# Will this change to a Trainium2 kernel pass its check?

The kernel runs 3 model parts in a row (starcoder3, gmlpb, pe) on the 8 cores of one Trainium2 chip. It is written with Tile and Bass and kept as a source tree under src/, which a build step joins into one file. The check builds it, runs it in the instruction-level simulator with the race detector on, and compares the outputs with a reference. The source before the change passes.

## The change

~~~diff
--- a/src/common/vectors.py
+++ b/src/common/vectors.py
@@ -1,7 +1,7 @@
 from src.common.clock import Count
 from src.common.kit import BF, F32
 TABLE = [
-    ("starcoder3_g_a", 24), ("starcoder3_b_a", 24), ("starcoder3_b_q", 3), ("starcoder3_b_k", 1), ("starcoder3_b_v", 1),
+    ("starcoder3_b_q", 3), ("starcoder3_b_k", 1), ("starcoder3_b_v", 1),
     ("starcoder3_g_m", 3), ("starcoder3_b_m", 3), ("starcoder3_b_up", 6),
     ("gmlpb_g_a0", 4), ("gmlpb_b_a0", 4), ("gmlpb_g_a1", 4), ("gmlpb_b_a1", 4), ("gmlpb_b_pos0", 4), ("gmlpb_b_pos1", 4),
     ("pe_g_a", 8), ("pe_b_a", 8), ("pe_b_q", 1), ("pe_b_k", 1), ("pe_b_v", 1), ("pe_g_m", 1), ("pe_b_m", 1), ("pe_b_up", 4),
@@ -14,7 +14,7 @@
     count = Count(s.tc, "vec_rows")
     for name, r in TABLE:
         v = s.ins[name].flatten() if len(s.ins[name].shape) > 1 else s.ins[name]
-        mark = count.add(s.act.e.dma_start(out=s.vec_rows[r0 : r0 + r, :], in_=v.rearrange("(r c) -> r c", c=128)), 16)
+        mark = count.add(s.sp.e.dma_start(out=s.vec_rows[r0 : r0 + r, :], in_=v.rearrange("(r c) -> r c", c=128)), 16)
         s.vec_at[name] = r0
         r0 += r
     s.vec_n = r0
--- a/src/star/first.py
+++ b/src/star/first.py
@@ -1,40 +1,39 @@
 from src.common.banks import half
-from src.common.clock import Count, Ring
-from src.common.kit import BF, F32, ALU, ACT, rows
+from src.common.clock import Ring
+from src.common.kit import BF, F32, ALU, ACT
 from src.common.plan import region
-from src.common.vectors import col
 from src.star.config import N, TILES, D
 def place(s):
     f, b, d = region(s, "F"), region(s, "B"), region(s, "D")
-    s.x = Ring([f.take(f"xin{i}", [128, D]) for i in range(3)])
-    s.xn = Ring([f.take(f"xn{i}", [128, 1024]) for i in range(3)])
+    s.x = Ring([f.take(f"xin{i}", [128, D]) for i in range(4)])
     s.wq = b.take("wq", [128, 24, 384])
     s.wkv = s.early.take("wkv", [128, 24, 4, 128])
     s.hT = (d.take("hTa", [128, 24, 384]), d.take("hTb", [128, 24, 256]))
     s.x80 = region(s, "D", 18432).take("x80", [80, D])
     s.ln_small = s.early.take("ln_small", [80, 48], F32)
     s.ln_all = s.early.take("ln_all", [128, TILES, 2], F32)
+    s.ga, s.ba = s.early.take("ga", [128, 24]), s.early.take("ba", [128, 24])
 def load_first(s):
-    s.m["x"], s.x_read = {}, {}
-    s.m["wq"], s.m["wkv"] = [], []
     x = s.ins[N + "x"]
     s.m["x80"] = [s.stream.load(s.x80[16 * i : 16 * i + 16, :], x[s.ds(s.pid["sp"] * 16 + 128 * i, 16), :]) for i in range(TILES)]
-    s.act.wait(*s.m["x80"])
+    s.m["x"], s.m["wq"], s.m["wkv"] = {}, [], []
     for t in range(3):
-        count = Count(s.tc, f"x_tile{t}")
-        s.m["x"][t] = count.add(s.act.e.dma_start(out=s.x.slots[t], in_=x[t * 128 : (t + 1) * 128, :]), 16)
+        _load_x(s, t)
 def load_rest(s):
-    s.sp.wait(s.m["ln_all"])
     _load_w(s, 0)
     _load_w(s, 1)
     for t in (3, 4):
-        s.m["x"][t] = s.stream.load(s.x.slots[t % 3], s.ins[N + "x"][t * 128 : (t + 1) * 128, :], s.x_read[t - 3])
+        _load_x(s, t)
         _load_w(s, t - 1)
+def _load_x(s, t):
+    i, slot, free = s.x.open()
+    s.m["x"][t] = (i, slot, s.stream.load(slot, s.ins[N + "x"][t * 128 : (t + 1) * 128, :], free))
 def _load_w(s, g):
     k = slice(6 * g, 6 * g + 6)
-    marks = [s.stream.load(s.wkv[:, k, 2 * i : 2 * i + 2, :], rows(s.ins[N + w])[:, k].rearrange("p k (g c) -> p k g c", g=2)) for i, w in enumerate(("w_k", "w_v"))]
+    by_partition = lambda n: s.ins[N + n].rearrange("(p k) n -> p k n", p=128)[:, k]
+    marks = [s.stream.load(s.wkv[:, k, 2 * i : 2 * i + 2, :], by_partition(w).rearrange("p k (g c) -> p k g c", g=2)) for i, w in enumerate(("w_k", "w_v"))]
     s.m["wkv"] += [marks] * 6
-    s.m["wq"] += [s.stream.load(s.wq[:, k], rows(s.ins[N + "w_q"])[:, k])] * 6
+    s.m["wq"] += [s.stream.load(s.wq[:, k], by_partition("w_q"))] * 6
 def stats(s):
     dve, act, sm = s.dve, s.act, s.ln_small
     dve.wait(s.m["x80"])
@@ -50,33 +49,34 @@
     s.m["ln_all"] = s.exchange.gather("ln", s.ln_all, sm[:, 36:38], "R (i p) c -> S (R p) i c", [ready], p=16)
     s.m["ln_read"] = s.exchange.read
 def finish(s, t):
-    dve, x = s.dve, s.x.slots[t % 3]
-    dve.wait(s.m["ln_all"], s.m["x"][t])
+    dve, (i, x, loaded) = s.dve, s.m["x"][t]
+    dve.wait(s.m["ln_all"], loaded)
     for piece in range(3):
-        i, xn = s.xn.take(dve)
-        mark = dve.mark(dve.e.tensor_scalar(xn, x[:, piece * 1024 : (piece + 1) * 1024], s.ln_all[:, t, 0:1], s.ln_all[:, t, 1:2], ALU.subtract, ALU.mult))
-        _turn(s, t, piece, i, xn, mark)
-    s.x_read[t] = [mark]
-def _turn(s, t, piece, i, xn, ready):
+        c = x[:, piece * 1024 : (piece + 1) * 1024]
+        mark = dve.mark(dve.e.tensor_scalar(c, c, s.ln_all[:, t, 0:1], s.ln_all[:, t, 1:2], ALU.subtract, ALU.mult))
+    for piece in range(3):
+        last = _turn(s, t, piece, x.rearrange("p (q k) -> p k q", k=24), mark)
+    s.x.give(i, last)
+def _turn(s, t, piece, x, ready):
     b, ps = s.turn_ring.take(s.pe)
     s.pe.wait(ready, s.m["ident"])
     for k in range(8):
-        last = s.pe.e.transpose(half(ps)[:, k * 128 : (k + 1) * 128], xn[:, k * 128 : (k + 1) * 128], s.c["ident"])
+        last = s.pe.e.transpose(half(ps)[:, k * 128 : (k + 1) * 128], x[:, piece * 8 + k], s.c["ident"])
     done = s.pe.mark(last)
-    s.xn.give(i, done)
     p, c = (0, t) if t < 3 else (1, t - 3)
     out = s.hT[p][:, piece * 8 : piece * 8 + 8, c * 128 : (c + 1) * 128]
-    clock = s.dve if piece == 2 and t < 3 else s.act
+    clock = s.dve if piece == 2 and t in (1, 2) else s.act
     clock.wait(done, s.m["x80_read"])
     src = half(ps).rearrange("p (k t) -> p k t", k=8)
     copied = clock.mark(clock.e.copy(out, src) if clock is s.act else clock.e.tensor_copy(out, src))
     s.turn_ring.give(b, copied)
     s.m["raw", p, piece, c] = copied
+    return done
 def gain(s, p, every=99):
     s.m["h", p] = []
     for k in range(24):
         e = s.dve if k % every == every - 1 else s.pool
-        e.wait(s.m["vec"], *(s.m["raw", p, k // 8, c] for c in range((3, 2)[p])))
+        e.wait(s.m["tables_raw"], *(s.m["raw", p, k // 8, c] for c in range((3, 2)[p])))
         h = s.hT[p][:, k]
-        s.m["h", p].append(e.mark(e.e.tensor_scalar(h, h, col(s, N + "g_a", k), col(s, N + "b_a", k), ALU.mult, ALU.add)))
+        s.m["h", p].append(e.mark(e.e.tensor_scalar(h, h, s.ga[:, k : k + 1], s.ba[:, k : k + 1], ALU.mult, ALU.add)))
 
--- a/src/star/order.py
+++ b/src/star/order.py
@@ -8,19 +8,20 @@
 def front(s):
     B = s.banks.ring
     s.m["eps"] = s.dve.mark(s.dve.e.memset(s.eps, 1e-5))
+    _small_loads(s)
     s.act.wait(s.m["eps"])
     s.act.e.activation(s.ln_small[:, 47:48], s.eps[:80], ACT.Sqrt)
     first.load_first(s)
-    _small_loads(s)
+    vectors.load(s)
     consts.build(s)
     s.turn_ring = B(5, 6, 7)
     first.stats(s)
     for raw, o in zip(s.raw_tables, (s.cos, s.sin)):
         s.m["tables"] = rope.table(s, raw, s.m["tables_raw"], 5, 64, True, s.wide, s.turn_ring, o)
+    for t in range(3):
+        first.finish(s, t)
     vectors.turn(s, s.turn_ring)
     qkv.scale_bias(s)
-    for t in range(3):
-        first.finish(s, t)
     first.load_rest(s)
     first.gain(s, 0)
     accs = [B(j).take(s.pe) for j in range(4)]
@@ -59,9 +60,10 @@
     s.attention = units
 def _small_loads(s):
     raw = Count(s.tc, "tables_raw")
+    for t, n in ((s.ga, "g_a"), (s.ba, "b_a")):
+        raw.add(s.act.e.dma_start(out=t, in_=s.ins[N + n].rearrange("(p k) -> p k", p=128)), 16)
     for t, n in zip(s.raw_tables, ("cos", "sin")):
         s.m["tables_raw"] = raw.add(s.act.e.dma_start(out=t, in_=s.ins[N + n].rearrange("(t p) w -> p t w", p=128)), 16)
-    vectors.load(s)
 def _units(s):
     for u in range(18):
         if u < 15:
~~~

## Review

The diff moves x tile loads to s.stream, drops the xn ring, normalises in place and permutes k. Its old lines showed xn slots guarded by the xn ring and x slots by x_read marks of the tensor_scalar. This look asks how Ring.open, take and give and Count keep their marks.

~~~text
$ cat -n src/common/clock.py | sed -n '1,41p'
1	class Count:
2	    def __init__(self, tc, name):
3	        self.name, self.sem, self.n = name, tc.alloc_semaphore(name), 0
4	    def add(self, ins, by=1):
5	        ins.then_inc(self.sem, by)
6	        return self.expect(by)
7	    def expect(self, by):
8	        self.n += by
9	        return (self, self.n)
10	class Clock(Count):
11	    def __init__(self, tc, engine, name):
12	        super().__init__(tc, name)
13	        self.e, self.seen = engine, {}
14	    def wait(self, *marks):
15	        for mark in marks:
16	            if mark is None:
17	                continue
18	            if isinstance(mark, list):
19	                self.wait(*mark)
20	                continue
21	            count, n = mark
22	            if self.seen.get(count.name, 0) < n:
23	                self.e.wait_ge(count.sem, n)
24	                self.seen[count.name] = n
25	    def mark(self, ins):
26	        return self.add(ins)
27	class Ring:
28	    def __init__(self, slots):
29	        self.slots, self.credit, self.n = slots, [[] for _ in slots], 0
30	    def take(self, clock):
31	        i, slot, marks = self.open()
32	        clock.wait(*marks)
33	        return i, slot
34	    def open(self):
35	        i = self.n % len(self.slots)
36	        self.n += 1
37	        marks, self.credit[i] = self.credit[i], None
38	        assert marks is not None, "the slot's last readers come later in the program"
39	        return i, self.slots[i], marks
40	    def give(self, i, *marks):
41	        self.credit[i] = [*(self.credit[i] or []), *marks]
~~~

The diff shows that weights and x80 go through s.stream.load, and now the x tiles too. This look asks which queue the stream uses, how many semaphores it holds, and how its waits are formed.

~~~text
$ cat -n src/common/stream.py | sed -n '1,20p'
1	from src.common.clock import Count
2	RING = 10
3	class Stream:
4	    def __init__(self, tc, sp):
5	        self.sp, self.n = sp, 0
6	        self.lanes = [Count(tc, f"lane{i}") for i in range(RING)]
7	        self.last = [None] * RING
8	    def load(self, out, in_, after=()):
9	        lane = self.n % RING
10	        self.sp.wait(self.last[lane], *after)
11	        mark = self.lanes[lane].add(self.sp.e.dma_start(out=out, in_=in_), 16)
12	        self.last[lane] = mark
13	        self.n += 1
14	        return mark
15	    def slices(self, out, in_, step, after=()):
16	        marks, total = [], out.shape[1]
17	        for k in range(0, total, step):
18	            n = min(step, total - k)
19	            marks += [self.load(out[:, k : k + n], in_[:, k : k + n], after)] * n
20	        return marks
~~~

The diff reorders front in order.py. This look asks how front, the small loads and the later phases stand in the unchanged file, on which engines.

~~~text
$ cat -n src/star/order.py | sed -n '1,70p'
1	from src.common import consts, rope, vectors
2	from src.common.clock import Count
3	from src.common.kit import ACT
4	from src.gmlp import plan as gplan
5	from src.pe import plan as eplan
6	from src.star import attend, down, first, norm2, out, qkv, up
7	from src.star.config import N
8	def front(s):
9	    B = s.banks.ring
10	    s.m["eps"] = s.dve.mark(s.dve.e.memset(s.eps, 1e-5))
11	    s.act.wait(s.m["eps"])
12	    s.act.e.activation(s.ln_small[:, 47:48], s.eps[:80], ACT.Sqrt)
13	    first.load_first(s)
14	    _small_loads(s)
15	    consts.build(s)
16	    s.turn_ring = B(5, 6, 7)
17	    first.stats(s)
18	    for raw, o in zip(s.raw_tables, (s.cos, s.sin)):
19	        s.m["tables"] = rope.table(s, raw, s.m["tables_raw"], 5, 64, True, s.wide, s.turn_ring, o)
20	    vectors.turn(s, s.turn_ring)
21	    qkv.scale_bias(s)
22	    for t in range(3):
23	        first.finish(s, t)
24	    first.load_rest(s)
25	    first.gain(s, 0)
26	    accs = [B(j).take(s.pe) for j in range(4)]
27	    for k in range(24):
28	        if k % 6 == 0:
29	            qkv.own_weights(s, k // 6)
30	        qkv.chunk(s, 0, k, accs)
31	        if k == 3:
32	            first.finish(s, 3)
33	        if k == 9:
34	            first.finish(s, 4)
35	    s.m["rows_gone"] = [(s.dve, s.dve.n), (s.pe, s.pe.n)]
36	    first.gain(s, 1, 4)
37	    qkv.send_kv(s, 0, *accs[3], B(3))
38	    for j in range(3):
39	        qkv.evacuate(s, 0, j, *accs[j], B(j))
40	        qkv.rotate(s, 0, j, s.turn_ring)
41	    accs = B(0, 1)
42	    s.score_ring, s.flip_ring, s.mix_ring = B(2, 3, 4), B(5, 6), B(7)
43	    qkv.send_kv(s, 1, *qkv.block(s, 1, None, accs), accs)
44	    out.load(s, s.pid["sp"])
45	    up.load(s, [s.m["tables"], s.m["ln_read"], *s.m["rows_gone"], s.m["acc", 0, 2], s.m["kv", 1]])
46	    qkv.receive_kv(s, 0)
47	    qkv.rotate(s, 0, None, s.flip_ring)
48	    qkv.turn_v(s, (0, 1, 2), s.flip_ring)
49	    units = _units(s)
50	    for j in range(3):
51	        acc = qkv.block(s, 1, j, accs)
52	        qkv.evacuate(s, 1, j, *acc, accs)
53	        qkv.rotate(s, 1, j, s.flip_ring)
54	        for _ in range(3):
55	            next(units)
56	    qkv.receive_kv(s, 1)
57	    qkv.rotate(s, 1, None, s.flip_ring)
58	    qkv.turn_v(s, (3, 4), s.flip_ring)
59	    s.attention = units
60	def _small_loads(s):
61	    raw = Count(s.tc, "tables_raw")
62	    for t, n in zip(s.raw_tables, ("cos", "sin")):
63	        s.m["tables_raw"] = raw.add(s.act.e.dma_start(out=t, in_=s.ins[N + n].rearrange("(t p) w -> p t w", p=128)), 16)
64	    vectors.load(s)
65	def _units(s):
66	    for u in range(18):
67	        if u < 15:
68	            attend.scores(s, u, s.score_ring)
69	            attend.soften(s, u, s.score_ring)
70	        if u >= 3 and u % 3 == 2:
~~~

The first.py place function takes from regions F, B and D and from s.early. This look asks where each region starts and ends in SBUF bytes.

~~~text
$ cat -n src/common/plan.py | sed -n '1,14p'
1	from src.common.arena import Region
2	from src.common.kit import KB
3	SPANS = {
4	    "G": (0, 30),
5	    "A": (30, 66),
6	    "B": (66, 102),
7	    "C": (102, 120),
8	    "D": (120, 150),
9	    "E": (150, 180),
10	    "F": (180, 206),
11	}
12	def region(s, span, first=0, last=None):
13	    a, b = SPANS[span]
14	    return Region(s.arena, a * KB + first, a * KB + last if last else b * KB)
~~~

The change drops three xn slots, adds a fourth xin slot and takes ga and ba from s.early. This look asks how the arena places tiles and whether it refuses overflow.

~~~text
$ cat -n src/common/arena.py | sed -n '1,33p'
1	from src.common.kit import BF, F32, KB
2	SBUF_BYTES = 206 * KB
3	WIDTH = {BF: 2, F32: 4}
4	class Arena:
5	    def __init__(self, nc, stack):
6	        self.nc, self.placed, self.names = nc, [], set()
7	        self.start = (nc.sbuf_base + 31) // 32 * 32
8	        self.slab = stack.enter_context(nc.sbuf_tensor("slab", [128, SBUF_BYTES // 2], BF))
9	        assert nc.sbuf_base >= self.start + SBUF_BYTES
10	        self.banks = [stack.enter_context(nc.psum_tensor(f"bank{i}", [128, 512], F32)) for i in range(8)]
11	    def at(self, name, byte, shape, dtype=BF):
12	        n = WIDTH[dtype]
13	        for s in shape[1:]:
14	            n *= s
15	        assert byte % 32 == 0 and byte + n <= SBUF_BYTES, (name, byte, n)
16	        assert name not in self.names, name
17	        self.names.add(name)
18	        t = self.nc.alloc_sbuf_tensor_at(name, list(shape), dtype, offset=self.start + byte)
19	        self.placed.append(t)
20	        return t[tuple(slice(None) for _ in shape)]
21	class Region:
22	    def __init__(self, arena, first, last):
23	        self.arena, self.first, self.last, self.at_ = arena, first, last, first
24	    def take(self, name, shape, dtype=BF):
25	        n = WIDTH[dtype]
26	        for s in shape[1:]:
27	            n *= s
28	        t = self.arena.at(name, self.at_, shape, dtype)
29	        self.at_ += (n + 31) // 32 * 32
30	        assert self.at_ <= self.last, (name, self.at_, self.last)
31	        return t
32	    def reset(self):
33	        self.at_ = self.first
~~~

clock.py, stream.py and arena.py showed marks, ten lanes on sp, and byte offsets refused past a region's end. Hazards: slots in F, ga and ba in s.early, the lost wait on ln_all, the k order, scalar dtype. plan.py lines 3 to 11 put F at 180 to 206 KB, B at 66 to 102 and D at 120 to 150. This look asks which files take memory from each region.

~~~text
$ grep -rnE 'region\(|Region\(|\.at\(|reset\(\)' src
src/pe/plan.py:7:    f, a, c, b = region(s, "F"), region(s, "A"), region(s, "C", 6144), region(s, "B")
src/pe/plan.py:24:    s.elm = region(s, "E", 28672).take("elm", [48, D])
src/pe/plan.py:25:    s.ebo = region(s, "F", 24 * 1024 + 1536).take("ebo", [1, 128])
src/pe/plan.py:28:    g = region(s, "G", 2304, 4864)
src/pe/plan.py:31:    q = region(s, "G", s.xown_byte, s.xown_byte + 4096)
src/pe/plan.py:32:    r = region(s, "G", s.xown_byte + 8192, s.q_byte)
src/schedule.py:31:    g = s.g = region(s, "G")
src/schedule.py:36:    early = s.early = region(s, "A")
src/common/arena.py:28:        t = self.arena.at(name, self.at_, shape, dtype)
src/common/plan.py:12:def region(s, span, first=0, last=None):
src/common/plan.py:14:    return Region(s.arena, a * KB + first, a * KB + last if last else b * KB)
src/gmlp/plan.py:5:    f, c, a = region(s, "F"), region(s, "C", 6144), region(s, "A")
src/gmlp/plan.py:8:    d = region(s, "D")
src/gmlp/plan.py:10:    old = region(s, "G", s.xown_byte)
src/gmlp/plan.py:19:    s.rows_a, s.rows_c = d.take("rows_a", [128, 1024]), region(s, "D", 28672).take("rows_c", [128, 1024])
src/star/down.py:7:    s.wd = region(s, "B").take("wd", [128, 6, D])
src/star/down.py:8:    e = region(s, "E")
src/star/down.py:10:    s.bd80 = region(s, "E").take("bd80", [80, D])
src/star/down.py:11:    s.part = [region(s, "E", 10240).take("part0", [128, TILES, 512]), one, e.take("part2", [128, TILES, 1536])]
src/star/down.py:13:    s.red = [region(s, "E", at).take("red0", [80, 512]), region(s, "E", at + 1024).take("red1", [80, 1024])]
src/star/down.py:14:    s.y0 = region(s, "C").take("y0", [80, D])
src/star/down.py:15:    s.got = region(s, "D").take("got", [80, 8, 1536])
src/star/first.py:8:    f, b, d = region(s, "F"), region(s, "B"), region(s, "D")
src/star/first.py:14:    s.x80 = region(s, "D", 18432).take("x80", [80, D])
src/star/norm2.py:9:    t = region(s, "G", 2304, 2304 + 2560)
src/star/norm2.py:15:    d = region(s, "D")
src/star/up.py:6:    s.wu = region(s, "A").take("wu", [128, 24, 768])
src/star/up.py:7:    q = region(s, "G", s.q_byte)
src/star/attend.py:7:    f = region(s, "F")
src/star/attend.py:11:    e = region(s, "E")
src/star/qkv.py:14:    s.x2s = region(s, "G", at).take("x2s", [80, 8, 384])
src/star/qkv.py:15:    c = region(s, "B", 18432)
src/star/out.py:6:    c, g = region(s, "C"), s.g
src/star/out.py:11:    tail = region(s, "F", 24 * 1024)
~~~

order.py lines 21 to 30 call qkv.scale_bias, own_weights and chunk. This look asks how they index wq, wkv and hT by k, and what they wait for.

~~~text
$ cat -n src/star/qkv.py | sed -n '1,60p'
1	from src.common import rope
2	from src.common.banks import half
3	from src.common.clock import Ring
4	from src.common.kit import F32, ALU, ACT
5	from src.common.plan import region
6	from src.common.vectors import col
7	from src.star.config import N, SCALE, T, PASSES
8	def place(s):
9	    g = s.g
10	    s.q, s.k, s.vT, s.v = (g.take(n, sh) for n, sh in (("q", [128, 3, T]), ("k", [128, T]), ("vT", [128, T]), ("v", [128, 5, 128])))
11	    at = g.at_ - g.first
12	    s.rope_s = Ring([g.take(f"rope_s{i}", [128, 384]) for i in range(4)])
13	    s.rope_a, s.rope_b = (Ring([g.take(f"rope_{n}{i}", [128, 384]) for i in range(2)]) for n in "ab")
14	    s.x2s = region(s, "G", at).take("x2s", [80, 8, 384])
15	    c = region(s, "B", 18432)
16	    s.wkv_own = c.take("wkv_own", [128, 24, 4, 16])
17	    s.kv_own = [c.take(f"kv_own{p}", [128, n // 2]) for p, (_, n) in enumerate(PASSES)]
18	    s.kv_all = [c.take(f"kv_all{p}", [128, 8, n // 2]) for p, (_, n) in enumerate(PASSES)]
19	def own_weights(s, g):
20	    k = slice(6 * g, 6 * g + 6)
21	    s.dve.wait(*s.m["wkv"][6 * g])
22	    s.m["wkv_own"] = [*s.m.get("wkv_own", []), *[s.dve.mark(s.dve.e.tensor_copy(s.wkv_own[:, k], s.wkv[:, k, :, s.ds(s.pid["dve"] * 16, 16)]))] * 6]
23	def _kv(s, p, k, ps):
24	    n = PASSES[p][1] // 2
25	    w = s.wkv_own[:, k].rearrange("p a c -> p (a c)")
26	    for h in range(2):
27	        last = s.pe.e.matmul(ps[64 * h : 64 * h + 64, :n], lhsT=w, rhs=s.hT[p][:, k, h * n : (h + 1) * n], start=k == 0, stop=k == 23)
28	    return last
29	def chunk(s, p, k, accs):
30	    pe = s.pe
31	    pe.wait(s.m["h", p][k], s.m["wkv_own"][k], s.m["wq"][k])
32	    n = PASSES[p][1]
33	    last = _kv(s, p, k, accs[3][1])
34	    if k == 23:
35	        s.m["kv", p] = pe.mark(last)
36	    for j in range(3):
37	        last = pe.e.matmul(accs[j][1][:, :n], lhsT=s.wq[:, k, j * 128 : (j + 1) * 128], rhs=s.hT[p][:, k], start=k == 0, stop=k == 23)
38	        if k == 23:
39	            s.m["acc", p, j] = pe.mark(last)
40	def block(s, p, j, ring):
41	    pe = s.pe
42	    n = PASSES[p][1]
43	    i, ps = ring.take(pe)
44	    for k in range(24):
45	        pe.wait(s.m["h", p][k])
46	        if j is None:
47	            last = _kv(s, p, k, ps)
48	        else:
49	            last = pe.e.matmul(ps[:, :n], lhsT=s.wq[:, k, j * 128 : (j + 1) * 128], rhs=s.hT[p][:, k], start=k == 0, stop=k == 23)
50	    s.m[("kv", p) if j is None else ("acc", p, j)] = pe.mark(last)
51	    return i, ps
52	def send_kv(s, p, i, ps, ring):
53	    n = PASSES[p][1] // 2
54	    s.dve.wait(s.m["kv", p])
55	    mark = s.dve.mark(s.dve.e.tensor_copy(s.kv_own[p], ps[:, :n]))
56	    ring.give(i, mark)
57	    s.m["kv_all", p] = s.exchange.gather(f"kv{p}", s.kv_all[p], s.kv_own[p], "R (b p) t -> S (R p) b t", [mark], p=16)
58	    s.m["kv_read", p] = s.exchange.read
59	def receive_kv(s, p):
60	    act, (t0, n) = s.act, PASSES[p]
~~~

order.py showed front as the opening of the star part. This look asks what runs before and after front, and what places tiles in which order.

~~~text
$ cat -n src/schedule.py | sed -n '1,65p'
1	from contextlib import ExitStack
2	from src.common import consts, vectors
3	from src.common.banks import Banks
4	from src.common.clock import Ring
5	from src.common.kit import F32
6	from src.common.plan import region
7	from src.common.state import State
8	from src.gmlp import order as gmlp
9	from src.gmlp import plan as gplan
10	from src.pe import order as pe
11	from src.pe import plan as eplan
12	from src.star import attend, down, first, norm2, out, qkv, up
13	from src.star import order as star
14	def run(tc, ins, outs):
15	    with ExitStack() as stack:
16	        s = State(tc, ins, stack)
17	        s.banks = Banks(s.arena)
18	        nc = tc.nc
19	        s.pid = {n: e.partition_id() for n, e in (("sp", nc.sync), ("pool", nc.gpsimd), ("dve", nc.vector), ("act", nc.scalar))}
20	        place(s)
21	        done = {}
22	        with tc.tile_critical(name="all", done=done):
23	            star.front(s)
24	            star.back(s)
25	            gmlp.run(s)
26	            pe.run(s)
27	            finish(s, done)
28	        with tc.If(s.pid["sp"] == 0):
29	            store(tc.nc, s, outs)
30	def place(s):
31	    g = s.g = region(s, "G")
32	    consts.place(s, g)
33	    vectors.place(s, g)
34	    s.cos, s.sin = g.take("cos", [128, 640]), g.take("sin", [128, 640])
35	    s.eps, s.bq_scaled = g.take("eps", [128, 1], F32), g.take("bq_scaled", [128, 3], F32)
36	    early = s.early = region(s, "A")
37	    s.wide = Ring([early.take(f"wide{i}", [128, 5, 128]) for i in range(2)])
38	    s.raw_tables = [early.take(n + "_raw", [128, 5, 64]) for n in ("cos", "sin")]
39	    first.place(s)
40	    out.place(s)
41	    norm2.place(s)
42	    s.q_byte = g.at_ - g.first
43	    qkv.place(s)
44	    up.place(s)
45	    attend.place(s)
46	    down.place(s)
47	    gplan.place(s)
48	    eplan.place(s)
49	def finish(s, done):
50	    s.pool.wait(*s.exchange.last, *s.exchange.reads)
51	    s.pool.mark(s.pool.e.nop())
52	    shown = {"all2": s.all2, "out1": s.out1, **{("all0", g): t for g, t in enumerate(s.all0)}}
53	    for key, t in shown.items():
54	        count, n = s.m[key]
55	        done[count.sem, n] = [t[:, :]]
56	    rest = [t[:] for t in s.arena.placed]
57	    for e in (s.pe, s.act, s.dve, s.pool):
58	        done[e.sem, e.n] = []
59	    done[s.act.sem, s.act.n] = rest + [b[:] for b in s.arena.banks]
60	def store(nc, s, outs):
61	    for g, (f, n) in enumerate(down.GROUPS):
62	        nc.sync.dma_start(out=outs[0][:, f * 512 : (f + n) * 512], in_=s.all0[g][:, :])
63	        if g == 0:
64	            nc.sync.dma_start(out=outs[1], in_=s.out1[:, :])
65	    nc.sync.dma_start(out=outs[2], in_=s.all2[:, :])
~~~

schedule.py showed front running first and places in G and A; chunk pairs wq, wkv and hT by k. Open hazards: wu over ga and ba, F tiles after x. The region list put wu at the start of A, where s.early also begins, so ga and ba may lie under it. This look asks whether up.load passes the wait list of order.py line 45 to each load.

~~~text
$ cat -n src/star/up.py | sed -n '1,23p'
1	from src.common.kit import ACT, rows
2	from src.common.plan import region
3	from src.common.vectors import col
4	from src.star.config import N, CHUNKS, T
5	def place(s):
6	    s.wu = region(s, "A").take("wu", [128, 24, 768])
7	    q = region(s, "G", s.q_byte)
8	    s.hid = q.take("hid", [128, 6, T])
9	def load(s, after):
10	    s.m["wu"] = s.stream.slices(s.wu, rows(s.ins[N + "w_up"]), 4, after)
11	def block(s, c, m, ring):
12	    f, n = CHUNKS[c]
13	    t0, w = f * 128, n * 128
14	    pe, act = s.pe, s.act
15	    b, ps = ring.take(pe)
16	    pe.wait(*(s.m["h2", t] for t in range(f, f + n)))
17	    for k in range(24):
18	        pe.wait(s.m["wu"][k])
19	        last = pe.e.matmul(ps[:, :w], lhsT=s.wu[:, k, m * 128 : (m + 1) * 128], rhs=s.h2[c][:, k // 3, k % 3], start=k == 0, stop=k == 23)
20	    done = pe.mark(last)
21	    act.wait(done)
22	    s.m["hid", c] = act.mark(act.e.activation(s.hid[:, m, t0 : t0 + w], ps[:, :w], ACT.Gelu_apprx_tanh, bias=col(s, N + "b_up", m), scale=1.0))
23	    ring.give(b, s.m["hid", c])
~~~

attend.py line 7 takes tiles from F, where the x slots lie and where PE now reads them directly. This look asks who writes those tiles first and after which waits.

~~~text
$ cat -n src/star/attend.py | sed -n '1,60p'
1	from src.common import softmax
2	from src.common.clock import Ring
3	from src.common.plan import region
4	from src.star.config import TILES
5	UNITS = [(t, h) for t in range(TILES) for h in range(3)]
6	def place(s):
7	    f = region(s, "F")
8	    s.soft = softmax.rings(f, "sm", 512)
9	    s.pT = Ring([f.take(f"pT{i}", [128, 4, 3, 128]) for i in range(2)])
10	    s.mix = [f.take(f"mix{t}", [128, 3, 128]) for t in range(TILES)]
11	    e = region(s, "E")
12	    s.mixall = [e.take(f"mixall{t}", [128, 8, 3, 128]) for t in range(TILES)]
13	    s.m["mix_read"] = []
14	def span(t):
15	    first = 0 if t < 4 else 1
16	    return first, t + 1 - first
17	def scores(s, u, ring):
18	    t, h = UNITS[u]
19	    r0, nb = span(t)
20	    n, pe = nb * 128, s.pe
21	    b, ps = ring.take(pe)
22	    need = [s.m["qk", p, j] for p in range(1 if t < 3 else 2) for j in (None, h)]
23	    pe.wait(*need, s.m["diag"], s.m["edge"], s.m["ident"])
24	    pe.e.matmul(ps[:, :n], lhsT=s.q[:, h, t * 128 : (t + 1) * 128], rhs=s.k[:, r0 * 128 : r0 * 128 + n], start=True, stop=False)
25	    if t >= 3:
26	        pe.e.matmul(ps[:, :128], lhsT=s.c["ident"], rhs=s.c["edge"], start=False, stop=False)
27	    last = pe.e.matmul(ps[:, n - 128 : n], lhsT=s.c["ident"], rhs=s.c["diag"], start=False, stop=True)
28	    s.m["s", u] = (b, ps, n, pe.mark(last))
29	def soften(s, u, ring):
30	    b, ps, n, mark = s.m["s", u]
31	    if u == 0:
32	        for e in (s.dve, s.act):
33	            e.wait(s.m["rows_gone"])
34	    s.m["p", u] = softmax.rows(s, b, ps, n, mark, ring, s.soft, s.dve)
35	def turn(s, u, ring):
36	    t, h = UNITS[u]
37	    clock = s.dve if u % 2 and t < 3 else s.act
38	    if h == 0:
39	        s.pT_now, s.m["pT"] = s.pT.open(), []
40	    i, pT, credit = s.pT_now
41	    clock.wait(*credit)
42	    nb = span(t)[1]
43	    s.m["pT"].append(softmax.turn(s, *s.m["p", u], nb, pT[:, :nb, h], ring, clock, s.soft))
44	def product(s, t, ring):
45	    r0, nb = span(t)
46	    pe = s.pe
47	    slot, pT, _ = s.pT_now
48	    b, ps = ring.take(pe)
49	    pe.wait(*s.m["pT"], *(s.m["v", r0 + k] for k in range(nb)))
50	    for k in range(nb):
51	        last = pe.e.matmul(ps[:, :384], lhsT=s.v[:, r0 + k], rhs=pT[:, k], start=k == 0, stop=k == nb - 1)
52	    done = pe.mark(last)
53	    s.pT.give(slot, done)
54	    s.dve.wait(done)
55	    mark = s.dve.mark(s.dve.e.tensor_copy(s.mix[t], ps[:, :384].rearrange("p (h t) -> p h t", h=3)))
56	    ring.give(b, mark)
57	    s.m["mix", t] = mark
58	def send(s, t):
59	    s.m["mixall", t] = s.exchange.gather(f"mix{t}", s.mixall[t], s.mix[t], "R p h t -> S p R h t", [s.m["mix", t]])
60	    s.m["mix_read"].append(s.exchange.read)
~~~

gain now hands ga and ba, taken without dtype and so BF by arena.py line 24, as scalar operands to tensor_scalar. This look asks which lines in docs/ state a dtype rule for the scalar operands of tensor_scalar or a per-partition scalar.

~~~text
$ grep -rnE 'tensor_scalar|[Pp]er-partition scalar|scalar operand' docs
(library or docs, not printed)
~~~

The grep pointed to 02-vector-engine.md lines 20 to 32. This look asks what the chip page says on the dtype of the two scalar slots.

~~~text
$ cat -n docs/trainium-docs/engines/02-vector-engine.md | sed -n '10,60p'
(library or docs, not printed)
~~~

The vector page allows a two-byte per-partition scalar on Vector and GpSimd if both slots share its dtype, and ga and ba do. What does the check return?

## Verdict

1. The change sends x and vector loads through sp, normalises x in place, turns it strided, and reads g_a and b_a from BF tiles ga and ba.
2. Memory: F holds four slots of 3072*2 = 6144 bytes, 24576 together, ending where out.py line 11 starts its tail. A holds 2560+1280+24576+192+64+64+64 = 28800 of 36864 bytes.
3. Slot reuse: the x tile 4 load waits on finish(0)'s last transpose through Ring.open and give. Attention tiles over F wait rows_gone on dve and act (attend.py 31-34); it includes pe.n after finish(4).
4. wu (up.py 6) covers ga and ba. up.load waits kv 1; block waits every h of pass 1 (qkv.py 44-50), so pool and dve reads precede it.
5. gain waits tables_raw at its full count of 4*16 = 64, so ga and ba are loaded.
6. Queues: x tile 4 needs finish(0), which waits for an earlier x load, ln_all, ident and a turn_ring bank. No cycle was found. The dropped ln_all wait guarded no shared bytes: wq and wkv have no earlier owner.
7. Values: hT row p of block k is channel 24p+k; wq, wkv, ga and ba use the same split.
8. Weightiest risk: BF scalars. 02-vector-engine.md 21-26 allows them when both match. Strided transpose acceptance was not read; it stays open but likely harmless.

Forecast: passes.

## The check

~~~text
tile_stack_starcoder3_gmlpb_pe.py: 39 modules, 1595 lines
Relative error of output 0 in the simulator: 5.284e-03
Relative error of output 1 in the simulator: 7.829e-03
Relative error of output 2 in the simulator: 8.529e-03
1 passed
~~~

## What the pass rests on

The check passed, with relative errors between 5.284e-03 and 8.529e-03. The in-place scheme makes PE the last reader of an x slot. With the slot freed on the dve mark instead, does the race detector report the tile 4 load against the transposes?

In first.py, finish frees an x slot with last, the PE mark of the third piece's transposes, and _load_x passes that credit to the sp load of tile 4 into slot 0. PE now reads the slot itself, so the old dve mark is too early. With mark given instead, sp waits for the normalising writes and not for the transposes of tile 0. The load uses lane 8, last used by a weight load, which orders nothing with PE. The DMA write and the PE reads of xin0 should then be a race.

~~~diff
--- a/src/star/first.py
+++ b/src/star/first.py
@@ -56,7 +56,7 @@
         mark = dve.mark(dve.e.tensor_scalar(c, c, s.ln_all[:, t, 0:1], s.ln_all[:, t, 1:2], ALU.subtract, ALU.mult))
     for piece in range(3):
         last = _turn(s, t, piece, x.rearrange("p (q k) -> p k q", k=24), mark)
-    s.x.give(i, last)
+    s.x.give(i, mark)
 def _turn(s, t, piece, x, ready):
     b, ps = s.turn_ring.take(s.pe)
     s.pe.wait(ready, s.m["ident"])
~~~

The build should succeed and the simulator's race detector should stop the run with RaceCondition on xin0, between the sp queue's DMA write of tile 4 and a PE transpose that reads tile 0.

~~~text
tile_stack_starcoder3_gmlpb_pe.py: 39 modules, 1595 lines
E   concourse.bass_interp.WorkerRaceCondition: Worker process crashed during simulation: 1 (exit code 1), 3 (exit code 1), 5 (exit code 1), 7 (exit code 1), 8 (exit code 1)
E   Worker 1 raised bass_rust.RaceCondition: Single-core race (core 0)
E   WRITE(timed_kernel/xin0_118) without proper synchronization with prior op READ(timed_kernel/xin0_118) which is PE instruction #11, but this WRITE is only synchronized with PE instructions through #10. The current op is SDMA packets on HWDGE queue of SP (qSPDynamicHW) engines 0,1,2,3,4,5,6,7,8,9,10,11,12,13,14,15 (#38 on engine 0).
E   Prior Instruction I-398 :  PE Matmult wait:S[dve]>=13 out=[dt.bfloat16@bank7_set:[[1024, 128], [1, 128]]] in=[dt.bfloat16@timed_kernel/ident_102_set:[[128, 128], [1, 128]], dt.bfloat16@timed_kernel/xin0_118_set:[[3072, 128], [24, 128]]] start_tensor_calc=True stop_tensor_calc=True is_transpose=True tile_size=(128, 128) tile_position=(0, 0)  layer=timed_kernel
E   Current Instruction I-530 :  SP DMACopy wait:S[dve]>=13 out=[dt.bfloat16@timed_kernel/xin0_118_set:[[3072, 128], [1, 3072]]] in=[dt.bfloat16@starcoder3_x_set+1572864:[[3072, 128], [1, 3072]]] queue=qSPDynamicHW mode=Copy oob_is_err=True cce_op=AluOpType.bypass single_packet=False ant_dge_precooked=True  update:S[lane8]+=16 layer=timed_kernel
E   Prior READ AP: PhysicalAccessPattern(ap=[[3072, 128], [24, 128]], offset=0, dtype=dt.bfloat16, dynamic_ap_info=None, memref='timed_kernel/xin0_118', memsetref='timed_kernel/xin0_118_set', shape_register=None, bass_ap=None)
E   Current WRITE AP: PhysicalAccessPattern(ap=[[3072, 128], [1, 3072]], offset=0, dtype=dt.bfloat16, dynamic_ap_info=None, memref='timed_kernel/xin0_118', memsetref='timed_kernel/xin0_118_set', shape_register=None, bass_ap=None)
E   Shadow view of prior READ:115
E   Shadow view of current WRITE:23
E   Prior Instruction Traceback:
E     File "test_sim_stack_starcoder3_gmlpb_pe.py", line 1161, in test_tile_stack_starcoder3_gmlpb_pe
E       _rtest()
E     File "test_sim_stack_starcoder3_gmlpb_pe.py", line 867, in test_tile_stack_starcoder3_gmlpb_pe
E       _ret = tile_stack_starcoder3_gmlpb_pe_kernel(tc, ins, outs)
E     File "src/main.py:17, in tile_stack_starcoder3_gmlpb_pe_kernel
E       schedule__run(tc, {k: whole(v) for k, v in ins.items()}, [whole(o) for o in outs])
E     File "src/schedule.py:23, in schedule__run
E       star_order__front(s)
E     File "src/star/order.py:22, in star_order__front
E       star_first__finish(s, t)
E     File "src/star/first.py:58, in star_first__finish
E       last = star_first___turn(s, t, piece, x.rearrange("p (q k) -> p k q", k=24), mark)
E     File "src/star/first.py:64, in star_first___turn
E       last = s.pe.e.transpose(common_banks__half(ps)[:, k * 128 : (k + 1) * 128], x[:, piece * 8 + k], s.c["ident"])
E   Current Instruction Traceback:
E     File "test_sim_stack_starcoder3_gmlpb_pe.py", line 1161, in test_tile_stack_starcoder3_gmlpb_pe
E       _rtest()
E     File "test_sim_stack_starcoder3_gmlpb_pe.py", line 867, in test_tile_stack_starcoder3_gmlpb_pe
E       _ret = tile_stack_starcoder3_gmlpb_pe_kernel(tc, ins, outs)
E     File "src/main.py:17, in tile_stack_starcoder3_gmlpb_pe_kernel
E       schedule__run(tc, {k: whole(v) for k, v in ins.items()}, [whole(o) for o in outs])
E     File "src/schedule.py:23, in schedule__run
E       star_order__front(s)
E     File "src/star/order.py:25, in star_order__front
E       star_first__load_rest(s)
E     File "src/star/first.py:26, in star_first__load_rest
E       star_first___load_x(s, t)
E     File "src/star/first.py:30, in star_first___load_x
E       s.m["x"][t] = (i, slot, s.stream.load(slot, s.ins[star_config__N + "x"][t * 128 : (t + 1) * 128, :], free))
E     File "src/common/stream.py:11, in load
E       mark = self.lanes[lane].add(self.sp.e.dma_start(out=out, in_=in_), 16)
E   caused by RuntimeError: in instruction I-530: OpDebugInfo(OpDebugInfoData { op_name: None, tensorizer_id: None, filename: Some("tile_stack_starcoder3_gmlpb_pe.py"), lineno: Some(198), bass_funcname: Some("common_stream__Stream.load"), kernel_name: Some("test_tile_stack_starcoder3_gmlpb_pe:timed_kernel"), 
E   (The other workers' errors are in this exception's `raised`, and on stderr.)
1 failed
~~~

## Why

In src/star/first.py the change normalises each x tile inside its own slot, so PE transposes read xin0 directly. The changed finish frees the slot with the PE mark of the last transpose; Ring.open hands that mark to the sp load of tile 4, which waits for it. With the dve mark given instead, worker 1 raised RaceCondition: the DMA write on qSPDynamicHW was not ordered after PE instruction #11, a transpose reading xin0. The runs do not isolate the other parts, such as ga and ba, the permuted weights or the dropped ln_all wait.

The reload of a used x slot waited for a mark of that slot's last reader, dve before the change and PE in the version that passed, while the run that put the earlier dve mark in place of the PE mark failed.

Read before the verdict: src/common/clock.py:1-41, src/common/stream.py:1-20, src/star/order.py:1-70, src/common/plan.py:1-14, src/common/arena.py:1-33, src/star/qkv.py:1-60, src/schedule.py:1-65, src/star/up.py:1-23, src/star/attend.py:1-60, docs/trainium-docs/engines/02-vector-engine.md:10-60.
